# Will this change to a Trainium2 kernel pass its check?

The kernel runs 4 model parts in a row (deberta, vae, musicgen, opt350) on the 8 cores of one Trainium2 chip. It is written with Tile and Bass and kept as a source tree under src/, which a build step joins into one file. The check builds it, runs it in the instruction-level simulator with the race detector on, and compares the outputs with a reference. The source before the change passes.

## The change

~~~diff
--- a/src/deberta/ffn.py
+++ b/src/deberta/ffn.py
@@ -8,18 +8,24 @@
 def expand(k, d):
     nc = k.nc
     with k.sections.open("d_up") as s:
+        step = lambda m, a: nc.tensor.matmul(
+            k.arena.bank(m % 6)[:, 0:MINE], d.w_up[m // 6][:, a, 128 * (m % 6):128 * (m % 6) + 128], d.x1b[a][:], start=a == 0, stop=a == KB - 1)
+        for a in (0, 3, 1, 4, 2, 5):
+            for m in range(6):
+                mm = nc.tensor.matmul(k.arena.bank(m)[:, 0:MINE], d.w_up[0][:, a, 128 * m:128 * m + 128], d.x1b[a][:], start=a == 0, stop=a == 5)
+                if a == 5:
+                    s.pe.up(mm)
         at = []
         for m in range(HB):
             if m > 5:
                 s.pe.after(s.act, at[m - 6])
-            ps = k.arena.bank(m % 6)[:, 0:MINE]
-            w, c = d.w_up[m // 6], 128 * (m % 6)
-            for a in range(KB):
-                mm = nc.tensor.matmul(ps, w[:, a, c:c + 128], d.x1b[:, a, :], start=a == 0, stop=a == KB - 1)
-            s.act.after(s.pe, s.pe.up(mm))
-            at.append(s.act.up(nc.scalar.activation(d.hid[:, m, :], ps, ACT.Gelu_apprx_tanh, bias=k.dp.col("b_up", m))))
+                for a in range(KB):
+                    mm = step(m, a)
+                s.pe.up(mm)
+            s.act.after(s.pe, m + 1)
+            at.append(s.act.up(nc.scalar.activation(d.hid[:, m, :], k.arena.bank(m % 6)[:, 0:MINE], ACT.Gelu_apprx_tanh, bias=k.dp.col("b_up", m))))
         tables.load(k, tables.LN_EXP)
-        s.pe.last(*d.w_up, d.x1b, k.arena.psum)
+        s.pe.last(*d.w_up, *d.x1b, k.arena.psum)
         s.act.last(d.hid, k.arena.psum, k.dp.cols)
 def contract(k, d):
     nc = k.nc
@@ -31,7 +37,7 @@
             s.pe.up(mm)
             ready.append(residual(k, s, m, "b_down", d.x1, d))
         finished = normalize(k, s, d.z, d.zb, d.work, d.sq, d.stat[:], (6, 7), ready, PARTS, lambda: keep_warm(k, 5, 11))
-        scaled(k, s, d, d.y0T, "g_m", "b_m", finished)
+        scaled(k, s, d, {b: d.y0T[:, b, :] for b in range(4)}, "g_m", "b_m", finished)
         s.pe.last(*d.w_down, d.hid, d.zb, d.sq, k.arena.psum, k.consts.ones, k.consts.eye)
         s.pool.last(d.z, d.zb)
         s.act.last(d.work, d.sq, d.stat, d.y0T, k.dp.cols, k.consts.eps, k.arena.psum)
--- a/src/deberta/out.py
+++ b/src/deberta/out.py
@@ -21,9 +21,9 @@
             pe.up(mm)
             ready.append(residual(k, s, m, "b_o", d.xoT, d))
         finished = normalize(k, s, d.z, d.zb, d.work, d.sq, d.stat[:], (6, 7), ready, PARTS, lambda: keep_warm(k, 5, 11))
-        scaled(k, s, d, d.x1b, "g_a", "b_a", finished)
-        s.act.last(d.x1b)
-        s.dve.last(d.x1b)
+        scaled(k, s, d, {b: out[:] for b, out in enumerate(d.x1b)}, "g_a", "b_a", finished)
+        s.act.last(*d.x1b[0:3])
+        s.dve.last(*d.x1b[3:6])
         tables.load(k, tables.GELU)
         for b in range(KB):
             dve.up(nc.vector.tensor_scalar(d.x1[:, b, :], d.work[:, b, :], k.dp.col("g_a", b), k.dp.col("b_a", b), ALU.mult, ALU.add))
--- a/src/deberta/plan.py
+++ b/src/deberta/plan.py
@@ -43,13 +43,14 @@
         self.z = at("d_z", [128, KB, MINE], F32, o)
         self.work = at("d_work", [128, KB, MINE], F32, o + 3_840)
         self.x1 = at("d_x1", [128, KB, MINE], F32, o + 7_680)
-        self.x1b = at("d_x1b", [128, KB, MINE], BF, o + 13_440)
+        self.x1b = [at(f"d_x1b{b}", [128, MINE], BF, o + 13_440 + 320 * b) for b in range(KB)]
         o += 15_360
         self.sq = at("d_sq", [128, KB, MINE], BF, o + 10_240)
         self.zb = at("d_zb", [128, KB, MINE], BF, o + 12_160)
         self.hid = at("d_hid", [128, HB, MINE], BF, o)
         self.stat = at("d_stat", [128, MINE], F32, DEBERTA_TOKENS + 11_520)
-        self.y0T = at("d_y0T", [128, KB, MINE], BF, o + 8_320)
+        self.y0T = at("d_y0T", [128, 4, MINE], BF, o + 8_320)
+        self.y0T_rest = at("d_y0T_rest", [128, KB - 4, MINE], BF, o + 9_600)
         self.y0 = at("d_y0", [HALF, 2, KB * 128], BF, o)
         self.home = at("d_home", [HALF, 8, 2, KB * 128], BF, VAE_WORK)
 
--- a/src/deberta/steps.py
+++ b/src/deberta/steps.py
@@ -7,13 +7,14 @@
     s.dve.after(s.pe)
     out = k.nc.vector.scalar_tensor_tensor(d.z[:, m, :], k.arena.bank(m)[:, 0:MINE], k.dp.col(bias, m), x[:, m, :], ALU.add, ALU.add)
     return rounded(k, s, d.z[:, m, :], d.zb[:, m, :], s.dve.up(out))
-def scaled(k, s, d, out, gain, bias, finished):
+def scaled(k, s, d, outs, gain, bias, finished):
     for engine, (b0, b1), n in zip((s.act, s.dve), PARTS, finished):
         engine.after(s.dve, n)
-        for b in range(b0, b1):
-            g, h = k.dp.col(gain, b), k.dp.col(bias, b)
-            if engine is s.act:
-                engine.up(k.nc.scalar.activation(out[:, b, :], d.work[:, b, :], ACT.Identity, bias=h, scale=g))
-            else:
-                engine.up(k.nc.vector.tensor_scalar(out[:, b, :], d.work[:, b, :], g, h, ALU.mult, ALU.add))
+        for b in (b for b in range(b0, b1) if b in outs):
+            scale_block(k, engine, s.act, outs[b], d.work[:, b, :], k.dp.col(gain, b), k.dp.col(bias, b))
+def scale_block(k, engine, act, out, c, gain, bias):
+    if engine is act:
+        engine.up(k.nc.scalar.activation(out, c, ACT.Identity, bias=bias, scale=gain))
+    else:
+        engine.up(k.nc.vector.tensor_scalar(out, c, gain, bias, ALU.mult, ALU.add))
 
--- a/src/deberta/turn_back.py
+++ b/src/deberta/turn_back.py
@@ -1,13 +1,19 @@
 from src.deberta.config import HALF, KB
+from src.deberta.steps import scale_block
 def run(k, d):
     nc = k.nc
+    source = lambda m: d.y0T[:, m, :] if m < 4 else d.y0T_rest[:, m - 4, :]
     with k.sections.open("d_turn_back") as s:
+        for b in (4, 5):
+            scale_block(k, s.dve, s.act, d.y0T_rest[:, b - 4, :], d.work[:, b, :], k.dp.col("g_m", b), k.dp.col("b_m", b))
+        s.dve.last(d.work, d.y0T_rest, k.dp.cols)
+        s.pe.after(s.dve)
         for p in range(2):
             ps = k.arena.bank_bf(p)[0:HALF, 0:KB * 128]
             for m in range(KB):
-                mm = nc.tensor.transpose(ps[:, 128 * m:128 * m + 128], d.y0T[:, m, HALF * p:HALF * p + HALF], k.consts.eye[:])
+                mm = nc.tensor.transpose(ps[:, 128 * m:128 * m + 128], source(m)[:, HALF * p:HALF * p + HALF], k.consts.eye[:])
             s.act.after(s.pe, s.pe.up(mm))
             s.act.up(nc.scalar.copy(d.y0[:, p, :], ps))
-        s.pe.last(d.y0T, k.arena.psum, k.consts.eye)
+        s.pe.last(d.y0T, d.y0T_rest, k.arena.psum, k.consts.eye)
         s.act.last(d.y0, k.arena.psum)
 
--- a/src/vae/attention.py
+++ b/src/vae/attention.py
@@ -66,11 +66,13 @@
             pe.after(dve, dve.up(out))
             mm = nc.tensor.transpose(k.arena.bank_bf(2)[:, block(m)], v.y1T[:, m, :], k.consts.eye[:])
         whole = pe.up(mm)
-        for m in range(KB):
-            mm = nc.tensor.transpose(k.arena.bank_bf(3)[0:64, block(m)], v.y1T[:, m, 1:MINE:2], k.consts.eye[:])
-        act.after(pe, pe.up(mm))
-        act.up(nc.scalar.copy(v.odd[:], k.arena.bank_bf(3)[0:64, 0:512]))
-        act.last(v.odd)
+        for half, (e, copy) in enumerate(((act, nc.scalar.copy), (dve, nc.vector.tensor_copy))):
+            ps, cols = k.arena.bank_bf(3 + half)[0:64, 0:256], slice(256 * half, 256 * half + 256)
+            for m in range(2):
+                mm = nc.tensor.transpose(ps[:, block(m)], v.y1T[:, 2 * half + m, 1:MINE:2], k.consts.eye[:])
+            e.after(pe, pe.up(mm))
+            e.up(copy(v.odd[:, cols], ps))
+            e.last(v.odd)
         act.after(pe, whole)
         act.up(nc.scalar.copy(v.y1[:], k.arena.bank_bf(2)[:, 0:512]))
         pe.last(v.qk, v.got_x, v.xr, v.p, v.pT, v.h3, v.mix, v.w["v"], v.w["o"], v.y1T, k.consts.eye, psum)
--- a/src/vae/layer.py
+++ b/src/vae/layer.py
@@ -12,9 +12,9 @@
 def run(k, v, y0T, beside):
     got = [g.got for g in v.norms]
     with Exchange(k, [got[0][:], got[1][:], got[2][:], v.got_x[:], v.rows[:]], 5) as x:
-        conv.prepare(k, v)
         conv.first_stats(k, v, y0T)
         x.gather(0, got[0][:], v.norms[0].pay[:])
+        conv.prepare(k, v)
         tables.load(k, tables.SILU)
         beside[0]()
         conv.first(k, v, y0T)
~~~

## Review

The change touches DeBERTa expansion, memory placement of x1b and y0T, the turn back, the VAE attention copies and the order of conv.prepare. Which files exist under src/, so that placement, sections and semaphores can be followed?

~~~text
$ wc -l src/*
     1 src/NAME
   206 src/build.py
    21 src/common/arena.py
    46 src/common/consts.py
    55 src/common/exchange.py
    12 src/common/gemm.py
    16 src/common/map.py
    34 src/common/norm.py
    32 src/common/params.py
    14 src/common/roots.py
    46 src/common/rows.py
    38 src/common/section.py
    26 src/common/softmax.py
    14 src/common/stream.py
     3 src/common/tables.py
     7 src/common/warm.py
   166 src/deberta/attention.py
    18 src/deberta/config.py
    38 src/deberta/ffn.py
    31 src/deberta/layer.py
    29 src/deberta/load.py
    33 src/deberta/out.py
    54 src/deberta/plan.py
   118 src/deberta/qkv.py
    18 src/deberta/steps.py
    12 src/deberta/turn_back.py
     8 src/main.py
    84 src/musicgen/attention.py
     9 src/musicgen/config.py
    17 src/musicgen/embed.py
    22 src/musicgen/layer.py
    55 src/musicgen/mlp.py
    25 src/musicgen/output.py
    43 src/musicgen/plan.py
    85 src/opt350/attention.py
     9 src/opt350/config.py
    24 src/opt350/layer.py
    42 src/opt350/plan.py
    70 src/opt350/tail.py
   108 src/schedule.py
    78 src/vae/attention.py
    10 src/vae/config.py
    91 src/vae/conv.py
    44 src/vae/edges.py
    31 src/vae/groupnorm.py
    30 src/vae/layer.py
     7 src/vae/output.py
    49 src/vae/plan.py
    43 src/vae/query.py
    30 src/vae/steps.py
  2102 total
~~~

The listing answers which files exist: src/deberta/plan.py has 54 lines and holds the changed placements. Which offsets do d_x1b, d_y0T, d_work, d_hid and the other DeBERTa tensors have?

~~~text
$ cat -n src/deberta/plan.py | sed -n '1,54p'
1	from src.common.arena import BF, F32
2	from src.common.map import DEBERTA_DOWN, DEBERTA_TOKENS, DEBERTA_UP, VAE_WORK
3	from src.deberta.config import HALF, HB, KB, MINE, QUERIES, TOKENS, WINDOW
4	class Plan:
5	    def __init__(self, arena):
6	        at = arena.place
7	        self.w_up = [at(f"d_w_up{i}", [128, KB, 768], BF, DEBERTA_UP + 9_216 * i) for i in range(4)]
8	        self.w_down = [at(f"d_w_down{i}", [128, 6, KB * 128], BF, DEBERTA_DOWN + 9_216 * i) for i in range(4)]
9	        o = DEBERTA_TOKENS
10	        self.xT = at("d_xT", [128, KB, TOKENS], BF, o)
11	        self.x = [at(f"d_x{i}", [128, KB * 128], BF, o + 15_360 + 1_536 * i) for i in range(10)]
12	        self.s = [at(f"d_s{i}", [128, TOKENS], F32, o + 15_360 + 5_120 * i) for i in range(2)]
13	        self.p = [at(f"d_p{i}", [128, TOKENS], BF, o + 25_600 + 2_560 * i) for i in range(2)]
14	        o += 30_720
15	        self.w_qkv = [at(f"d_w_{n}", [128, KB, 192], BF, o + 2_304 * i) for i, n in enumerate("qkv")]
16	        o += 6_912
17	        self.kT = [at(f"d_kT{i}", [128, TOKENS], BF, o + 2_560 * i) for i in range(2)]
18	        o += 5_120
19	        self.qT = [at(f"d_qT{i}", [128, QUERIES], BF, o + 1_280 * i) for i in range(2)]
20	        self.v = at("d_v", [128, TOKENS // 128, 192], BF, o + 2_560)
21	        self.mix = at("d_mix", [128, 5, 192], BF, o + 6_400)
22	        o += 8_320
23	        self.win = [at(f"d_win{h}", [128, WINDOW], BF, o + 4_608 * h) for h in range(3)]
24	        o += 13_824
25	        self.pT = [at(f"d_pT{i}", [128, 10, 128], BF, o + 2_560 * i) for i in range(2)]
26	        self.xqT = at("d_xqT", [128, KB, QUERIES], BF, o)
27	        o += 7_680
28	        self.mixA = at("d_mixA", [128, 8, HALF], BF, o)
29	        self.mixB = at("d_mixB", [128, 8, HALF], BF, o + 1_280)
30	        self.gotA = at("d_gotA", [128, 8, HALF], BF, o + 2_560)
31	        self.gotB = at("d_gotB", [128, 8, HALF], BF, o + 3_840)
32	        o += 5_120
33	        self.small = at("d_small", [128, 15, 4], F32, o)
34	        self.b_rows = at("d_b_rows", [3, 192], BF, o + 256)
35	        self.b = at("d_b", [128, 6], F32, o + 640)
36	        o += 672
37	        self.w_oA = at("d_w_oA", [128, 4, KB * 128], BF, o)
38	        self.w_oB = at("d_w_oB", [128, 2, KB * 128], BF, o + 6_144)
39	        o += 9_216
40	        self.xoT = at("d_xoT", [128, KB, MINE], BF, o)
41	        self.end = o + 1_920
42	        o = DEBERTA_TOKENS
43	        self.z = at("d_z", [128, KB, MINE], F32, o)
44	        self.work = at("d_work", [128, KB, MINE], F32, o + 3_840)
45	        self.x1 = at("d_x1", [128, KB, MINE], F32, o + 7_680)
46	        self.x1b = at("d_x1b", [128, KB, MINE], BF, o + 13_440)
47	        o += 15_360
48	        self.sq = at("d_sq", [128, KB, MINE], BF, o + 10_240)
49	        self.zb = at("d_zb", [128, KB, MINE], BF, o + 12_160)
50	        self.hid = at("d_hid", [128, HB, MINE], BF, o)
51	        self.stat = at("d_stat", [128, MINE], F32, DEBERTA_TOKENS + 11_520)
52	        self.y0T = at("d_y0T", [128, KB, MINE], BF, o + 8_320)
53	        self.y0 = at("d_y0", [HALF, 2, KB * 128], BF, o)
54	        self.home = at("d_home", [HALF, 8, 2, KB * 128], BF, VAE_WORK)
~~~

The file listing shows src/common/section.py with 38 lines, where the sections used by the change are likely defined. How are engines, up, after and last defined?

~~~text
$ cat -n src/common/section.py | sed -n '1,38p'
1	ENGINES = ("tensor", "scalar", "vector", "gpsimd", "sync")
2	class Steps:
3	    def __init__(self, engine, sem, done):
4	        self.engine, self.sem, self.done, self.n = engine, sem, done, 0
5	    def up(self, inst, by=1):
6	        inst.then_inc(self.sem, by)
7	        self.n += by
8	        return self.n
9	    def after(self, other, n=None):
10	        if n != 0:
11	            self.engine.wait_ge(other.sem, other.n if n is None else n)
12	    def last(self, *tensors):
13	        assert self.n, "nothing counted yet"
14	        self.done.setdefault((self.sem, self.n), []).extend(t if hasattr(t, "space") and hasattr(t, "ap") and not hasattr(t, "alloc_name") else t[:] for t in tensors)
15	class Sections:
16	    def __init__(self, tc, nc, sets=2):
17	        self.tc, self.nc, self.turn = tc, nc, 0
18	        self.sets = [{e: tc.alloc_semaphore(f"step_{e}_{i}") for e in ENGINES[:4]} for i in range(sets)]
19	        self.dma = {}
20	    def open(self, name, dma=()):
21	        sems = self.sets[self.turn % len(self.sets)]
22	        self.turn += 1
23	        for d in dma:
24	            if d not in self.dma:
25	                self.dma[d] = self.tc.alloc_semaphore(f"dma_{d}")
26	        return Section(self, name, sems, {d: self.dma[d] for d in dma})
27	class Section:
28	    def __init__(self, owner, name, sems, dma):
29	        self.done = {}
30	        self.guard = owner.tc.tile_critical(name=name, done=self.done)
31	        nc = owner.nc
32	        self.pe, self.act, self.dve, self.pool = (Steps(getattr(nc, e), sems[e], self.done) for e in ENGINES[:4])
33	        self.dma = {d: Steps(nc.sync, sem, self.done) for d, sem in dma.items()}
34	    def __enter__(self):
35	        self.guard.__enter__()
36	        return self
37	    def __exit__(self, *error):
38	        return self.guard.__exit__(*error)
~~~

plan.py lines 46 and 52 show the old d_x1b and d_y0T, and lines 42 to 53 the neighbours; section.py line 18 creates two alternating sets of four semaphores, and done goes to tile_critical. Which steps does src/deberta/ffn.py perform in order?

~~~text
$ cat -n src/deberta/ffn.py | sed -n '1,38p'
1	from concourse import mybir
2	from src.common import tables
3	from src.common.norm import normalize
4	from src.common.warm import keep_warm
5	from src.deberta.config import HB, KB, MINE
6	from src.deberta.steps import PARTS, residual, scaled
7	ACT = mybir.ActivationFunctionType
8	def expand(k, d):
9	    nc = k.nc
10	    with k.sections.open("d_up") as s:
11	        at = []
12	        for m in range(HB):
13	            if m > 5:
14	                s.pe.after(s.act, at[m - 6])
15	            ps = k.arena.bank(m % 6)[:, 0:MINE]
16	            w, c = d.w_up[m // 6], 128 * (m % 6)
17	            for a in range(KB):
18	                mm = nc.tensor.matmul(ps, w[:, a, c:c + 128], d.x1b[:, a, :], start=a == 0, stop=a == KB - 1)
19	            s.act.after(s.pe, s.pe.up(mm))
20	            at.append(s.act.up(nc.scalar.activation(d.hid[:, m, :], ps, ACT.Gelu_apprx_tanh, bias=k.dp.col("b_up", m))))
21	        tables.load(k, tables.LN_EXP)
22	        s.pe.last(*d.w_up, d.x1b, k.arena.psum)
23	        s.act.last(d.hid, k.arena.psum, k.dp.cols)
24	def contract(k, d):
25	    nc = k.nc
26	    with k.sections.open("d_down") as s:
27	        ready = []
28	        for m in range(KB):
29	            for a in range(HB):
30	                mm = nc.tensor.matmul(k.arena.bank(m)[:, 0:MINE], d.w_down[a // 6][:, a % 6, 128 * m:128 * m + 128], d.hid[:, a, :], start=a == 0, stop=a == HB - 1)
31	            s.pe.up(mm)
32	            ready.append(residual(k, s, m, "b_down", d.x1, d))
33	        finished = normalize(k, s, d.z, d.zb, d.work, d.sq, d.stat[:], (6, 7), ready, PARTS, lambda: keep_warm(k, 5, 11))
34	        scaled(k, s, d, d.y0T, "g_m", "b_m", finished)
35	        s.pe.last(*d.w_down, d.hid, d.zb, d.sq, k.arena.psum, k.consts.ones, k.consts.eye)
36	        s.pool.last(d.z, d.zb)
37	        s.act.last(d.work, d.sq, d.stat, d.y0T, k.dp.cols, k.consts.eps, k.arena.psum)
38	        s.dve.last(d.z, d.work, d.sq, d.stat, d.x1, d.y0T, k.arena.psum, k.dp.cols)
~~~

The change splits d_x1b into six tensors; out.py lists blocks 0 to 2 under one ACT count and blocks 3 to 5 under one DVE count. Where does src/schedule.py emit turn_back between the VAE parts?

~~~text
$ cat -n src/schedule.py | sed -n '1,80p'
1	from contextlib import ExitStack
2	from src.common import tables
3	from src.common.arena import Arena
4	from src.common.consts import Consts
5	from src.common.map import PARAMS
6	from src.common.params import Params
7	from src.common.section import Sections
8	from src.common.stream import Stream
9	from src.common.warm import keep_warm
10	from src.deberta import layer as deberta
11	from src.deberta import load as deberta_load
12	from src.deberta import turn_back
13	from src.deberta.config import VECTORS as DEBERTA_VECTORS
14	from src.deberta.plan import Plan as DebertaPlan
15	from src.musicgen import embed
16	from src.musicgen import layer as musicgen
17	from src.musicgen import output as musicgen_output
18	from src.musicgen.config import VECTORS as MUSICGEN_VECTORS
19	from src.musicgen.plan import Plan as MusicgenPlan
20	from src.opt350 import attention as opt_attention
21	from src.opt350 import layer as opt350
22	from src.opt350.config import VECTORS as OPT_VECTORS
23	from src.opt350.plan import Plan as OptPlan
24	from src.vae import edges
25	from src.vae import layer as vae
26	from src.vae import output as vae_output
27	from src.vae.config import VECTORS as VAE_VECTORS
28	from src.vae.plan import Plan as VaePlan
29	class Kernel:
30	    def __init__(self, tc, ins, outs, stack):
31	        self.tc, self.nc, self.ins, self.outs = tc, tc.nc, ins, outs
32	        self.arena = Arena(tc, stack)
33	        self.consts = Consts(self.nc, self.arena, 0)
34	        self.sections = Sections(tc, self.nc)
35	        self.stream = Stream(tc, self.nc.sync, "stream", 12)
36	        self.start = Stream(tc, self.nc.scalar, "start", 2)
37	        self.side = Stream(tc, self.nc.gpsimd, "side", 4)
38	    def read_index(self):
39	        self.parity_v = self.nc.vector.partition_id() % 2
40	        self.rank_g = self.nc.gpsimd.partition_id()
41	        self.parity_g = self.rank_g % 2
42	def params(k, layer, prefix, names, slot):
43	    vectors = [(n, k.ins[prefix + n] if n != "time" else k.ins[prefix + n][0, :]) for n in names]
44	    return Params(k, layer, vectors, PARAMS + 512 * slot, k.side)
45	def after_norm(k, m, e):
46	    musicgen.load(k, m, "mem", "co", "up")
47	    edges.load(k, e)
48	    k.consts.load_rest(k.side)
49	    k.vp = params(k, "v", "vae_", VAE_VECTORS, 1)
50	    k.mp = params(k, "m", "musicgen_", MUSICGEN_VECTORS, 2)
51	    k.op = params(k, "o", "opt350_", OPT_VECTORS, 3)
52	def between(k, m, o):
53	    musicgen.load(k, m, "down")
54	    opt350.load(k, o, "k_past")
55	    k.consts.cast()
56	    for p in (k.vp, k.mp, k.op):
57	        p.turn(7)
58	def beside_vae(k, d, e, m, o):
59	    def first():
60	        turn_back.run(k, d)
61	        k.stream.hold(e.norms[0].got[:])
62	        opt350.load(k, o, "v_past")
63	    def second():
64	        embed.keys_of_memory(k, m)
65	        k.stream.hold(e.norms[1].got[:])
66	        opt350.load(k, o, "q", "k", "v", "o")
67	    def third():
68	        k.stream.hold(e.got_x[:])
69	        opt350.load(k, o, "up")
70	    return first, second, third
71	def last_stores(k, m, e, only):
72	    vae_output.store_output(k, e, only)
73	    musicgen_output.store(k, m)
74	def run(tc, ins, outs):
75	    with ExitStack() as stack:
76	        stack.enter_context(tc.manual_schedule())
77	        k = Kernel(tc, ins, outs, stack)
78	        nc = k.nc
79	        d, e, m, o = DebertaPlan(k.arena), VaePlan(k.arena), MusicgenPlan(k.arena), OptPlan(k.arena)
80	        k.read_index()
~~~

The diff gives half of the odd columns to the vector engine in src/vae/attention.py and adds PSUM bank 4. What increments and waits surround those lines, and who else uses banks 3 and 4?

~~~text
$ cat -n src/vae/attention.py | sed -n '1,78p'
1	from concourse import mybir
2	from src.vae.config import KB, MINE, SCALE
3	from src.vae.steps import block, keep, spread_out
4	ALU, ACT = mybir.AluOpType, mybir.ActivationFunctionType
5	ONE, TWO = (0, 1, 5, 6), (2, 3, 4, 7)
6	def turn_x(k, s, v, first, banks):
7	    nc, steps = k.nc, []
8	    for i, (bank, e) in enumerate(zip(banks, (s.act, s.dve))):
9	        ps = k.arena.bank_bf(bank).rearrange("p (r c) -> p r c", r=2)
10	        for r in range(2):
11	            for c in range(KB):
12	                mm = nc.tensor.transpose(ps[:, r, block(c)], v.got_x[:, first + 2 * i + r, c, :], k.consts.eye[:])
13	        e.after(s.pe, s.pe.up(mm))
14	        copy = nc.scalar.copy if i == 0 else nc.vector.tensor_copy
15	        steps.append((e, e.up(copy(v.xr[:, first + 2 * i:first + 2 * i + 2, :], ps))))
16	    return steps
17	def attend(k, v):
18	    nc, bank, psum = k.nc, k.arena.bank, k.arena.psum
19	    with k.sections.open("v_attend") as s:
20	        pe, act, dve = s.pe, s.act, s.dve
21	        top, neg, total, inv = (v.top[:, j:j + 1] for j in range(4))
22	        turned = turn_x(k, s, v, 0, (0, 1))
23	        for n, t in ((0, top), (1, inv)):
24	            out = bank(5 + n).rearrange("p (r t) -> p r t", t=MINE)
25	            for c in range(KB):
26	                mm = nc.tensor.matmul(out, v.qk[:, c, :], v.got_x[:, 4 * n:4 * n + 4, c, :], start=c == 0, stop=c == KB - 1)
27	            dve.after(pe, pe.up(mm))
28	            dve.up(nc.vector.tensor_reduce(t, bank(5 + n), mybir.AxisListType.X, ALU.max))
29	        dve.after(dve)
30	        act.after(dve, dve.up(nc.vector.tensor_scalar(neg, top, inv, -SCALE, ALU.max, ALU.mult)))
31	        exp = act.up(nc.scalar.activation(v.p[:], bank(5, 2), ACT.Exp, bias=neg, scale=SCALE, accum_out=total))
32	        turned += turn_x(k, s, v, 4, (2, 3))
33	        dve.after(act, exp)
34	        dve.up(nc.vector.reciprocal(inv, total))
35	        dve.after(dve)
36	        for half, b in ((0, 4), (1, 7)):
37	            cols = v.p[:, 512 * half:512 * half + 512]
38	            pe.after(dve, dve.up(nc.vector.tensor_scalar(cols, cols, inv, None, ALU.mult)))
39	            ps = k.arena.bank_bf(b)[:, 0:512].rearrange("p (a t) -> p a t", t=MINE)
40	            for r in range(4):
41	                mm = nc.tensor.transpose(ps[:, r, :], cols[:, block(r)], k.consts.eye[:])
42	            pe.up(mm)
43	        at = pe.n
44	        for half, b, e in ((0, 4, dve), (1, 7, act)):
45	            e.after(pe, at - 1 + half)
46	            ps = k.arena.bank_bf(b)[:, 0:512].rearrange("p (a t) -> p a t", t=MINE)
47	            copy = nc.vector.tensor_copy if half == 0 else nc.scalar.copy
48	            e.up(copy(v.pT[:, 4 * half:4 * half + 4, :], ps))
49	        pe.after(*turned[1])
50	        for r in range(8):
51	            pe.after(*turned[r // 2])
52	            if r % 4 == 0:
53	                pe.after(dve if r == 0 else act)
54	            for m in range(KB):
55	                mm = nc.tensor.matmul(bank(ONE[m])[:, 0:MINE], v.xr[:, r, block(m)], v.pT[:, r, :], start=r == 0, stop=r == 7)
56	                if r == 7:
57	                    pe.up(mm)
58	        g, last_four = v.norms[2], [pe.n - KB + 1 + m for m in range(KB)]
59	        ready = keep(k, s, v.h3, ONE, last_four, scale=g.a, bias=g.b)
60	        at = spread_out(k, s, v.w["v"], v.h3, ready, TWO)
61	        ready = keep(k, s, v.mix, TWO, at, bias=k.vp.span("b_v", KB))
62	        at = spread_out(k, s, v.w["o"], v.mix, ready, ONE)
63	        for m in range(KB):
64	            dve.after(pe, at[m])
65	            out = nc.vector.scalar_tensor_tensor(v.y1T[:, m, :], bank(ONE[m])[:, 0:MINE], k.vp.col("b_o", m), v.x1[:, m, :], ALU.add, ALU.add)
66	            pe.after(dve, dve.up(out))
67	            mm = nc.tensor.transpose(k.arena.bank_bf(2)[:, block(m)], v.y1T[:, m, :], k.consts.eye[:])
68	        whole = pe.up(mm)
69	        for m in range(KB):
70	            mm = nc.tensor.transpose(k.arena.bank_bf(3)[0:64, block(m)], v.y1T[:, m, 1:MINE:2], k.consts.eye[:])
71	        act.after(pe, pe.up(mm))
72	        act.up(nc.scalar.copy(v.odd[:], k.arena.bank_bf(3)[0:64, 0:512]))
73	        act.last(v.odd)
74	        act.after(pe, whole)
75	        act.up(nc.scalar.copy(v.y1[:], k.arena.bank_bf(2)[:, 0:512]))
76	        pe.last(v.qk, v.got_x, v.xr, v.p, v.pT, v.h3, v.mix, v.w["v"], v.w["o"], v.y1T, k.consts.eye, psum)
77	        act.last(v.p, v.top, v.pT, v.xr, v.h3, v.mix, v.y1, g.a, g.b, k.vp.cols, psum)
78	        dve.last(v.p, v.top, v.pT, v.xr, v.h3, v.mix, v.x1, v.y1T, g.a, g.b, k.vp.cols, psum)
~~~

turn_back is called as beside[0], after conv.first_stats in the diff, and src/vae/attention.py lines 69 to 75 copy on the scalar engine. What does the rest of src/schedule.py run between the DeBERTa contraction and the VAE layer?

~~~text
$ cat -n src/schedule.py | sed -n '80,108p'
80	        k.read_index()
81	        k.consts.load_eye(k.start)
82	        deberta_load.first(k, d)
83	        keep_warm(k, 4, 8, k.consts.ones)
84	        tables.load(k, tables.LN_EXP)
85	        nc.gpsimd.keepalive_nop([nc.gpsimd.lower_ap(d.x[6][:])])
86	        deberta_load.second(k, d)
87	        k.stream.hold(d.win[2][:])
88	        deberta_load.third(k, d)
89	        k.dp = params(k, "d", "deberta_", DEBERTA_VECTORS, 0)
90	        vae.load(k, e, "c1")
91	        deberta.project_and_mix(k, d)
92	        k.stream.hold(d.gotB[64:128])
93	        vae.load(k, e, "c2", *"kvqo")
94	        musicgen.load(k, m, "ck", "cv", "q", "k", "v", "o", "cq")
95	        k.dp.turn(7)
96	        deberta.feed_forward(k, d, lambda: after_norm(k, m, e), lambda: between(k, m, o))
97	        vae.run(k, e, d.y0T, beside_vae(k, d, e, m, o))
98	        k.stream.hold(e.rows[:])
99	        opt350.load(k, o, "down")
100	        opt_attention.clear(k, o)
101	        only = dict(cond=nc.sync.partition_id() == 0)
102	        opt_attention.turn_keys(k, o, 2)
103	        homes = [vae_output.home(e), deberta.home(d)]
104	        musicgen.run(k, m, e.rows, o.xT, homes, lambda i: opt_attention.turn_keys(k, o, i))
105	        k.stream.hold(m.got_rows[:])
106	        deberta.store_output(k, d, only)
107	        ride = m.y2[:], m.y2_mine[:], "R p c -> S (R p) c"
108	        opt350.run(k, o, lambda: musicgen_output.fold_rows(k, m), ride, lambda: last_stores(k, m, e, only))
~~~

The open question is which bytes of d_work other networks use. What are the base addresses in src/common/map.py?

~~~text
$ cat -n src/common/map.py | sed -n '1,16p'
1	PARAMS = 5_376
2	EDGES = 7_424
3	VAE_WEIGHTS = 7_936
4	MUSICGEN_WORK = VAE_WEIGHTS
5	OPT_WORK = 33_408
6	DEBERTA_UP = VAE_WEIGHTS + 40_960
7	OPT_WEIGHTS = DEBERTA_UP
8	MUSICGEN_DOWN = OPT_WEIGHTS + 16_384
9	DEBERTA_DOWN = DEBERTA_UP + 36_864
10	VAE_WORK = DEBERTA_DOWN
11	DEBERTA_TOKENS = DEBERTA_DOWN + 36_864
12	OPT_DOWN = DEBERTA_TOKENS
13	OPT_TURNED = DEBERTA_TOKENS + 8_192
14	HOME_1 = DEBERTA_TOKENS + 18_432
15	DEBERTA_HEADS = DEBERTA_TOKENS + 30_720
16	MUSICGEN_WEIGHTS = DEBERTA_HEADS
~~~

Which engine scales which blocks into d_x1b and d_y0T depends on PARTS, which ffn.py imports from src/deberta/steps.py. What is its value?

~~~text
$ cat -n src/deberta/steps.py | sed -n '1,18p'
1	from concourse import mybir
2	from src.common.norm import rounded
3	from src.deberta.config import MINE
4	ALU, ACT = mybir.AluOpType, mybir.ActivationFunctionType
5	PARTS = ((0, 3), (3, 6))
6	def residual(k, s, m, bias, x, d):
7	    s.dve.after(s.pe)
8	    out = k.nc.vector.scalar_tensor_tensor(d.z[:, m, :], k.arena.bank(m)[:, 0:MINE], k.dp.col(bias, m), x[:, m, :], ALU.add, ALU.add)
9	    return rounded(k, s, d.z[:, m, :], d.zb[:, m, :], s.dve.up(out))
10	def scaled(k, s, d, out, gain, bias, finished):
11	    for engine, (b0, b1), n in zip((s.act, s.dve), PARTS, finished):
12	        engine.after(s.dve, n)
13	        for b in range(b0, b1):
14	            g, h = k.dp.col(gain, b), k.dp.col(bias, b)
15	            if engine is s.act:
16	                engine.up(k.nc.scalar.activation(out[:, b, :], d.work[:, b, :], ACT.Identity, bias=h, scale=g))
17	            else:
18	                engine.up(k.nc.vector.tensor_scalar(out[:, b, :], d.work[:, b, :], g, h, ALU.mult, ALU.add))
~~~

src/vae/attention.py lines 59 to 62 use keep and spread_out around banks 3 and 4. Which engine reads each bank there and where does the tensor engine wait for it?

~~~text
$ cat -n src/vae/steps.py | sed -n '1,30p'
1	from concourse import mybir
2	from src.vae.config import KB, MINE
3	ALU, ACT = mybir.AluOpType, mybir.ActivationFunctionType
4	def block(m):
5	    return slice(128 * m, 128 * m + 128)
6	def spread_out(k, s, w, h, ready, banks):
7	    for a in range(KB):
8	        if ready:
9	            s.pe.after(*ready[a])
10	        for m in range(KB):
11	            mm = k.nc.tensor.matmul(k.arena.bank(banks[m])[:, 0:MINE], w[:, a, block(m)], h[:, a, :], start=a == 0, stop=a == KB - 1)
12	            if a == KB - 1:
13	                s.pe.up(mm)
14	    return [s.pe.n - KB + 1 + m for m in range(KB)]
15	def keep(k, s, out, banks, at, scale=None, bias=None):
16	    steps = []
17	    for m in range(KB):
18	        ps = k.arena.bank(banks[m])[:, 0:MINE]
19	        a, b = (t[:, m:m + 1] if t is not None else None for t in (scale, bias))
20	        e = s.act if m % 2 == 0 else s.dve
21	        e.after(s.pe, at[m])
22	        if m % 2 == 0:
23	            more = {key: value for key, value in (("scale", a), ("bias", b)) if value is not None}
24	            e.up(k.nc.scalar.activation(out[:, m, :], ps, ACT.Identity, **more))
25	        elif a is None or b is None:
26	            e.up(k.nc.vector.tensor_scalar(out[:, m, :], ps, b if a is None else a, None, ALU.add if a is None else ALU.mult))
27	        else:
28	            e.up(k.nc.vector.tensor_scalar(out[:, m, :], ps, a, b, ALU.mult, ALU.add))
29	        steps.append((e, e.n))
30	    return steps
~~~

steps.py line 5 gives PARTS as (0, 3) and (3, 6); the reset rules of the sections are still open. Which pages of docs/ state the rules for tile_critical, done= and the counts?

~~~text
$ grep -rnE 'done=|tile_critical|\bdone\b.*semaphore' docs
(library or docs, not printed)
~~~

The docs grep points to docs/trainium-docs/programming-models/02-tile.md lines 118 to 160. How do sections with done= start, and do counts of shared semaphores restart?

~~~text
$ cat -n docs/trainium-docs/programming-models/02-tile.md | sed -n '116,168p'
(library or docs, not printed)
~~~

02-tile.md lines 118 to 161 say that Tile adds the entry count to listed waits, holds increments until the earlier count is complete, and orders aliases at the edges. Still open are the rules of src/build.py, which was not read. Does the changed kernel pass the check?

## Verdict

1. Memory: six d_x1b blocks of 320 bytes fill the old 1,920 at +13,440. d_y0T takes 1,280 bytes from +8,320 and d_y0T_rest starts at +9,600, ending at +10,240, where d_sq starts (plan.py 48 to 52).
2. PARTS (steps.py 5) gives blocks 0 to 2 to ACT and 3 to 5 to DVE, so the new lists in out.py are true.
3. Expansion: block 0 starts and block 5 stops each of six separate banks. PE counts 1 to 6, then 7 onward, match ACT's m + 1; at[m - 6] still guards bank reuse.
4. The heaviest risk is the late read of d_work in turn_back. VAE_WORK lies below DEBERTA_TOKENS (map.py 10 and 11); opt350's down weights are loaded after vae.run (schedule.py 97 to 99). d_down lists d_work under ACT and DVE (ffn.py 37 and 38), so Tile adds the wait. PE waits for both new DVE steps.
5. Reused semaphore: 02-tile.md 157 adds the entry count to listed waits and holds increments until the earlier section is complete.
6. VAE: banks 3 and 4 held mix; spread_out waits for each keep step before (src/vae/steps.py 8 to 9). Both engines list v.odd.
7. src/build.py was not read and stays open, with low weight. Likely outcome: passes.

Forecast: passes.

## The check

~~~text
tile_stack_deberta_vae_musicgen_opt350.py: 48 modules, 1961 lines
Relative error of output 0 in the simulator: 2.821e-03
Relative error of output 1 in the simulator: 3.837e-03
Relative error of output 2 in the simulator: 4.698e-03
Relative error of output 3 in the simulator: 9.250e-03
1 passed
~~~

## What the pass rests on

The check passed with four relative errors between 2.821e-03 and 9.250e-03. A safety choice is the new wait of the tensor engine for the two vector steps that write d.y0T_rest in src/deberta/turn_back.py. How does the kernel fail if just that wait is removed?

In src/deberta/turn_back.py, s.pe.after(s.dve) makes the tensor engine wait for both vector steps that write blocks 4 and 5 into d.y0T_rest, before it transposes them. Writer and reader stand in one tile_critical body, where Tile adds no waits between instructions, and no other wait of this section joins the two engines. Without it the transposes can read bytes that still belong to an alias such as the d_s placement on that range. The kernel should fail in the simulator, likely by a stale read or a data race on d_y0T_rest.

~~~diff
--- a/src/deberta/turn_back.py
+++ b/src/deberta/turn_back.py
@@ -7,7 +7,6 @@
         for b in (4, 5):
             scale_block(k, s.dve, s.act, d.y0T_rest[:, b - 4, :], d.work[:, b, :], k.dp.col("g_m", b), k.dp.col("b_m", b))
         s.dve.last(d.work, d.y0T_rest, k.dp.cols)
-        s.pe.after(s.dve)
         for p in range(2):
             ps = k.arena.bank_bf(p)[0:HALF, 0:KB * 128]
             for m in range(KB):
~~~

The build should succeed. The run should fail at the transposes of d_y0T_rest in turn_back.py: likely a bad read of bytes last written through an aliasing tensor, otherwise a race between the vector writes and the tensor engine reads.

~~~text
tile_stack_deberta_vae_musicgen_opt350.py: 48 modules, 1960 lines
E   concourse.bass_interp.WorkerRaceCondition: Worker process crashed during simulation: 1 (exit code 1), 2 (exit code 1), 3 (exit code 1), 4 (exit code 1), 5 (exit code 1), 6 (exit code 1), 7 (exit code 1), 8 (exit code 1)
E   Worker 1 raised bass_rust.RaceCondition: Single-core race (core 0)
E   WRITE(timed_kernel/d_y0T_rest_164) without proper synchronization with prior op READ(timed_kernel/d_y0T_rest_164) which is PE instruction #937, but this WRITE is only synchronized with PE instructions through #921.
E   Prior Instruction I-2233 :  PE Matmult out=[dt.bfloat16@psum_set+512:[[8192, 80], [1, 128]]] in=[dt.bfloat16@timed_kernel/eye_97_set:[[128, 128], [1, 128]], dt.bfloat16@timed_kernel/d_y0T_rest_164_set:[[320, 128], [1, 80]]] start_tensor_calc=True stop_tensor_calc=True is_transpose=True tile_size=(128, 128) tile_position=(0, 0)  layer=timed_kernel
E   Current Instruction I-2227 : DVE TensorScalarPtr out=[dt.bfloat16@timed_kernel/d_y0T_rest_164_set:[[320, 128], [1, 160]]] in=[dt.float32@timed_kernel/d_work_151_set+640:[[960, 128], [1, 160]], dt.float32@timed_kernel/d_cols_427_set+28:[[60, 128], [1, 1]], dt.float32@timed_kernel/d_cols_427_set+34:[[60, 128], [1, 1]]] op0=AluOpType.mult reverse0=False op1=AluOpType.add reverse1=False apply_transpose=False is_tensor_scalar_addr=False is_scalar_tensor_tensor=False is_tensor_tensor_scan=False negate_second_output=False  update:S[step_vector_1]++1 layer=timed_kernel
E   Prior READ AP: PhysicalAccessPattern(ap=[[320, 128], [1, 80]], offset=0, dtype=dt.bfloat16, dynamic_ap_info=None, memref='timed_kernel/d_y0T_rest_164', memsetref='timed_kernel/d_y0T_rest_164_set', shape_register=None, bass_ap=None)
E   Current WRITE AP: PhysicalAccessPattern(ap=[[320, 128], [1, 160]], offset=0, dtype=dt.bfloat16, dynamic_ap_info=None, memref='timed_kernel/d_y0T_rest_164', memsetref='timed_kernel/d_y0T_rest_164_set', shape_register=None, bass_ap=None)
E   Shadow view of prior READ:1123
E   Shadow view of current WRITE:1162
E   Prior Instruction Traceback:
E     File "test_sim_stack_deberta_vae_musicgen_opt350.py", line 1161, in test_tile_stack_deberta_vae_musicgen_opt350
E       _rtest()
E     File "test_sim_stack_deberta_vae_musicgen_opt350.py", line 867, in test_tile_stack_deberta_vae_musicgen_opt350
E       _ret = tile_stack_deberta_vae_musicgen_opt350_kernel(tc, ins, outs)
E     File "src/main.py:8, in tile_stack_deberta_vae_musicgen_opt350_kernel
E       schedule__run(tc, ins, outs)
E     File "src/schedule.py:97, in schedule__run
E       vae_layer__run(k, e, d.y0T, schedule__beside_vae(k, d, e, m, o))
E     File "src/vae/layer.py:19, in vae_layer__run
E       beside[0]()
E     File "src/schedule.py:60, in first
E       deberta_turn_back__run(k, d)
E     File "src/deberta/turn_back.py:13, in deberta_turn_back__run
E       mm = nc.tensor.transpose(ps[:, 128 * m:128 * m + 128], source(m)[:, deberta_config__HALF * p:deberta_config__HALF * p + deberta_config__HALF], k.consts.eye[:])
E   Current Instruction Traceback:
E     File "test_sim_stack_deberta_vae_musicgen_opt350.py", line 1161, in test_tile_stack_deberta_vae_musicgen_opt350
E       _rtest()
E     File "test_sim_stack_deberta_vae_musicgen_opt350.py", line 867, in test_tile_stack_deberta_vae_musicgen_opt350
E       _ret = tile_stack_deberta_vae_musicgen_opt350_kernel(tc, ins, outs)
E     File "src/main.py:8, in tile_stack_deberta_vae_musicgen_opt350_kernel
E       schedule__run(tc, ins, outs)
E     File "src/schedule.py:97, in schedule__run
E       vae_layer__run(k, e, d.y0T, schedule__beside_vae(k, d, e, m, o))
E     File "src/vae/layer.py:19, in vae_layer__run
E       beside[0]()
E     File "src/schedule.py:60, in first
E       deberta_turn_back__run(k, d)
E     File "src/deberta/turn_back.py:8, in deberta_turn_back__run
E       deberta_steps__scale_block(k, s.dve, s.act, d.y0T_rest[:, b - 4, :], d.work[:, b, :], k.dp.col("g_m", b), k.dp.col("b_m", b))
E     File "src/deberta/steps.py:19, in deberta_steps__scale_block
E       engine.up(k.nc.vector.tensor_scalar(out, c, gain, bias, deberta_steps__ALU.mult, deberta_steps__ALU.add))
E   caused by RuntimeError: in instruction I-2227: OpDebugInfo(OpDebugInfoData { op_name: None, tensorizer_id: None, filename: Some("tile_stack_deberta_vae_musicgen_opt350.py"), lineno: Some(840), bass_funcname: Some("deberta_steps__scale_block"), kernel_name: Some("test_tile_stack_deberta_vae_musicgen_opt350:timed_kernel"), 
E   (The other workers' errors are in this exception's `raised`, and on stderr.)
1 failed
~~~

## Why

In src/deberta/turn_back.py the vector engine now writes blocks 4 and 5 into d_y0T_rest, and the tensor engine transposes them in the same section. According to 02-tile.md, Tile puts no waits between the instructions of a tile_critical body, so s.pe.after(s.dve) supplies this one. With only that line removed, worker 1 raised a RaceCondition: the vector write of block 4 was not ordered with the tensor engine's read of it. With the line, the changed kernel passed. The runs do not isolate the reordered expansion, the split d_x1b, the VAE copies or the moved conv.prepare.

In these runs, vector writes and tensor-engine reads of d_y0T_rest in one section held with a wait between them and raced without it; the source before the change, which passed, wrote those blocks in the earlier section d_down.

Read before the verdict: src/deberta/plan.py:1-54, src/common/section.py:1-38, src/deberta/ffn.py:1-38, src/schedule.py:1-80, src/vae/attention.py:1-78, src/schedule.py:80-108, src/common/map.py:1-16, src/deberta/steps.py:1-18, src/vae/steps.py:1-30, docs/trainium-docs/programming-models/02-tile.md:116-168.
